# Will this change to a Trainium2 kernel pass its check?

The kernel runs 3 model parts in a row (beit, dsv2, gptneo) on the 8 cores of one Trainium2 chip. It is written with Tile and Bass and kept as a source tree under src/, which a build step joins into one file. The check builds it, runs it in the instruction-level simulator with the race detector on, and compares the outputs with a reference. The source before the change passes.

## The change

~~~diff
--- a/src/beit/norm.py
+++ b/src/beit/norm.py
@@ -1,18 +1,19 @@
 from src.beit.config import D, EPS, KT, OWN, T, TT
 from src.common import norms
-from src.common.banks import TURN, WIDE
+from src.common.banks import TURN
 from src.common.types import ALU, BF
 def run(env):
     nc, sb = env.nc, env.sb
-    for pair in ((0, 1), (2, 3)):
-        for t, (mean, rstd) in zip(pair, norms.rows_mean_rstd(env, [sb[f"beit.in{t}"] for t in pair], D, EPS)):
-            nc.vector.tensor_scalar(sb[f"beit.xn{t}"][:], sb[f"beit.in{t}"][:], mean, rstd, ALU.subtract, ALU.mult)
+    for t in range(TT):
+        ((mean, rstd),) = norms.rows_mean_rstd(env, [sb[f"beit.in{t}"]], D, EPS)
+        nc.vector.tensor_scalar(sb[f"beit.xn{t}"][:], sb[f"beit.in{t}"][:], mean, rstd, ALU.subtract, ALU.mult)
     env.vec.turn("beit")
     for j in range(KT):
-        ps = env.ps.take(WIDE, (T,), BF)
+        ps = env.ps.take(TURN, (T,), BF)
         for t in range(TT):
             nc.tensor.transpose(ps[:, t * 128 : (t + 1) * 128], sb[f"beit.xn{t}"][:, j * 128 : (j + 1) * 128], env.k["eye"])
         env.evac.affine(sb["beit.hT"][:, j, :], ps[:], env.vec("beit.g_a", j), env.vec("beit.b_a", j))
+        yield
 def own(env):
     nc, sb = env.nc, env.sb
     ps = env.ps.take(TURN, (KT, OWN), BF)
--- a/src/beit/plan.py
+++ b/src/beit/plan.py
@@ -5,14 +5,15 @@
 from src.common.types import BF, F32, SHARE
 BUFS = [
     *vectors.bufs("beit", VECTORS, "dsv2.hand"),
-    *(Buf(f"beit.in{t}", (D,), BF, "start", "beit.norm") for t in range(TT)),
-    *(Buf(f"beit.xn{t}", (D,), BF, "beit.norm", "beit.norm") for t in range(TT)),
-    Buf("beit.hT", (KT, T), BF, "beit.norm", "beit.qkv"),
+    *(Buf(f"beit.in{t}", (D,), BF, "start", "beit.qkv") for t in range(TT)),
+    *(Buf(f"beit.xn{t}", (D,), BF, "beit.qkv", "beit.qkv") for t in range(TT)),
+    Buf("beit.hT", (KT, T), BF, "beit.qkv", "beit.qkv"),
     *(Buf(f"beit.w_{n}", (KT, 128), BF, "start", "beit.qkv") for n in "qkv"),
-    Buf("beit.x_own", (D,), BF, "start", "beit.norm", OWN),
-    Buf("beit.base_a", (KT, OWN), F32, "beit.norm", "dsv2.hand"),
+    Buf("beit.x_own", (D,), BF, "beit.qkv", "beit.attention", OWN),
+    Buf("beit.base_a", (KT, OWN), F32, "beit.attention", "dsv2.hand"),
     Buf("beit.qT", (T,), BF, "beit.qkv", "beit.attention"),
     Buf("beit.kT", (T,), BF, "beit.qkv", "beit.attention"),
+    Buf("beit.vT", (T,), BF, "beit.qkv", "beit.attention"),
     Buf("beit.v", (TT, HEADS * DH), BF, "beit.qkv", "beit.attention"),
     Buf("beit.bias", (HEADS, SPAN), BF, "start", "beit.attention"),
     *(Buf(f"beit.p{i}", (T,), BF, "beit.attention", "beit.attention") for i in range(4)),
@@ -38,8 +39,8 @@
     ins = env.ins
     whole = lambda tile: tile[:]
     blocks = lambda ap: ap.rearrange("(j p) n -> p j n", p=128)
-    out = [Load(f"beit.in{t}", whole, ins["beit_x"][t * 128 : (t + 1) * 128, :]) for t in range(TT)]
-    out += vectors.loads("beit", VECTORS, ins)
+    out = [Load(f"beit.in{t}", whole, ins["beit_x"][t * 128 : (t + 1) * 128, :], ("sync", "scalar")[t % 2]) for t in range(TT)]
+    out += vectors.loads("beit", VECTORS, ins, "scalar")
     out += [Load(f"beit.w_{n}", whole, blocks(ins[f"beit_w_{n}"][:, :])) for n in "qkv"]
     out.append(Load("beit.bias", whole, windows(ins["beit_pos_bias"])))
     out.append(Load("beit.w_o", whole, blocks(ins["beit_w_o"][:, :])))
--- a/src/beit/qkv.py
+++ b/src/beit/qkv.py
@@ -1,18 +1,21 @@
 from src.beit.config import KT, SCALE, T, TT
-from src.common.banks import WIDE
-from src.common.matmul import accumulate
-from src.common.types import ACT, ALU
+from src.common.banks import TURN, WIDE
+from src.common.types import ACT, ALU, BF
 def run(env):
     nc, sb, hT = env.nc, env.sb, env.sb["beit.hT"]
-    for n in "qk":
-        ps = env.ps.take(WIDE, (T,))
-        accumulate(nc, ps[:], [(sb[f"beit.w_{n}"][:, j, :], hT[:, j, :]) for j in range(KT)])
-        if n == "q":
-            nc.vector.tensor_scalar(sb["beit.qT"][:], ps[:], env.vec("beit.b_q"), SCALE, ALU.add, ALU.mult)
-        else:
-            nc.scalar.activation(sb["beit.kT"][:], ps[:], ACT.Identity, bias=env.vec("beit.b_k"))
-    ps = env.ps.take(WIDE, (TT, 128))
+    q, k, vT = (env.ps.take(WIDE, (T,)) for _ in range(3))
+    yield
+    for j in range(KT):
+        for ps, n in ((q, "q"), (k, "k"), (vT, "v")):
+            nc.tensor.matmul(ps[:], lhsT=sb[f"beit.w_{n}"][:, j, :], rhs=hT[:, j, :], start=j == 0, stop=j == KT - 1)
+        yield
+    nc.vector.tensor_scalar(sb["beit.qT"][:], q[:], env.vec("beit.b_q"), SCALE, ALU.add, ALU.mult)
+    nc.scalar.activation(sb["beit.kT"][:], k[:], ACT.Identity, bias=env.vec("beit.b_k"))
+    env.evac.copy(sb["beit.vT"][:], vT[:])
+def values(env):
+    nc, sb = env.nc, env.sb
+    ps = env.ps.take(TURN, (TT, 128), BF)
     for t in range(TT):
-        accumulate(nc, ps[:, t, :], [(hT[:, j, t * 128 : (t + 1) * 128], sb["beit.w_v"][:, j, :]) for j in range(KT)])
+        nc.tensor.transpose(ps[:, t, :], sb["beit.vT"][:, t * 128 : (t + 1) * 128], env.k["eye"])
     env.evac.copy(sb["beit.v"][:], ps[:])
 
--- a/src/common/consts.py
+++ b/src/common/consts.py
@@ -2,10 +2,12 @@
 from src.common.types import ALU, AX, BF, F32, P
 COLS = {"eye": P, "flip": P, "turn": P, "mask": P, "ones": P, "fold": 16, "twin": P, "twin_turn": P}
 NEVER = -(2.0**100)
-BUFS = [Buf("const.all", (sum(COLS.values()),), BF, "start", "end"), Buf("const.wide", (P + 1,), F32, "start", "neo.attention")]
+BUFS = [Buf("const.all", (sum(COLS.values()),), BF, "start", "end"), Buf("const.wide", (P + 1,), F32, "start", "neo.attention"), Buf("const.idle", (512,), BF, "start", "end")]
 class Consts:
     def __init__(self, nc, arena):
         self.all, self.start, at = arena["const.all"], {}, 0
+        self.idle = arena["const.idle"]
+        nc.vector.memset(self.idle[:], 0.0)
         for n, c in COLS.items():
             self.start[n], at = at, at + c
         nc.gpsimd.memset(self["eye"], 0.0)
--- a/src/common/stream.py
+++ b/src/common/stream.py
@@ -1,15 +1,26 @@
 from typing import NamedTuple
 from src.common.order import after
-RING = 40
+RING = 64
 PIECE = 1024
+LIMIT, SMALL = 1 << 20, 1 << 16
 class Load(NamedTuple):
     buf: str
     dst: object
     src: object
+    queue: str = "sync"
+class Piece(NamedTuple):
+    buf: str
+    dst: object
+    src: object
+    queue: str
+    bytes: int
 def cut(load, tile):
     dst, n = load.dst(tile), load.src.shape[-1]
     k = next(k for k in range(min(n, PIECE), 0, -1) if n % k == 0)
-    return [(dst[..., c : c + k], load.src[..., c : c + k]) for c in range(0, n, k)]
+    size = 2 * k
+    for s in dst.shape[:-1]:
+        size *= s
+    return [Piece(load.buf, dst[..., c : c + k], load.src[..., c : c + k], load.queue, size) for c in range(0, n, k)]
 class Stream:
     def __init__(self, env, loads):
         self.env, self.waiting, self.turn = env, {}, 0
@@ -20,15 +31,26 @@
         loads = self.waiting.pop(stage, ())
         if not loads:
             return
-        pieces = [(load.buf, dst, src) for load in loads for dst, src in cut(load, self.env.sb[load.buf])]
-        names = list(dict.fromkeys(load.buf for load in loads))
-        assert len(names) <= RING
-        sems = {name: self.sems[(self.turn + i) % RING] for i, name in enumerate(names)}
-        self.turn += len(names)
-        done = {(sems[name], 16 * sum(buf == name for buf, _, _ in pieces)): [self.env.sb[name][:]] for name in names}
+        groups = {}
+        for i, p in enumerate(p for load in loads for p in cut(load, self.env.sb[load.buf])):
+            groups.setdefault((p.buf, i if p.bytes > SMALL else None), []).append(p)
+        assert len(groups) <= RING, f"{stage}: {len(groups)} groups"
+        sems = {key: self.sems[(self.turn + i) % RING] for i, key in enumerate(groups)}
+        self.turn += len(groups)
+        done = {(sems[key], 16 * len(pieces)): [self.env.sb[key[0]][:]] for key, pieces in groups.items()}
         with self.env.tc.tile_critical(name=f"stream_{stage.replace('.', '_')}", done=done) as section:
-            for buf, dst, src in pieces:
-                self.env.nc.sync.dma_start(dst, src).then_inc(sems[buf], 16)
+            self._start(groups, sems)
         if gate is not None:
             after(self.env.tc, section, gate)
+    def _start(self, groups, sems):
+        nc, flying = self.env.nc, []
+        for key, pieces in groups.items():
+            size = sum(p.bytes for p in pieces)
+            while flying and sum(s for s, _, _ in flying) + size > LIMIT:
+                _, sem, value = flying.pop(0)
+                nc.sync.wait_ge(sem, value)
+            for p in pieces:
+                getattr(nc, p.queue).dma_start(p.dst, p.src).then_inc(sems[key], 16)
+            if pieces[0].queue == "sync":
+                flying.append((size, sems[key], 16 * len(pieces)))
 
--- a/src/common/vectors.py
+++ b/src/common/vectors.py
@@ -5,10 +5,10 @@
 def bufs(layer, columns, last):
     n = sum(c[2] for c in columns)
     return [Buf(f"{layer}.vec_rows", (128,), BF, "start", last, n), Buf(f"{layer}.vec", (n,), F32, "start", last)]
-def loads(layer, columns, ins):
+def loads(layer, columns, ins, queue="sync"):
     out, at = [], 0
     for _, source, n in columns:
-        out.append(Load(f"{layer}.vec_rows", lambda tile, at=at, n=n: tile[at : at + n], ins[source][:].rearrange("(j p) -> j p", p=128)))
+        out.append(Load(f"{layer}.vec_rows", lambda tile, at=at, n=n: tile[at : at + n], ins[source][:].rearrange("(j p) -> j p", p=128), queue))
         at += n
     return out
 class Vectors:
--- /dev/null
+++ b/src/common/warm.py
@@ -0,0 +1,7 @@
+from src.common.banks import SMALL
+def spin(env, count, columns=512):
+    ps = env.ps.take(SMALL, (512,))
+    idle = env.k.idle
+    for _ in range(count):
+        env.nc.tensor.matmul(ps[:, :columns], lhsT=idle[:, :128], rhs=idle[:, :columns], start=True, stop=True)
+
--- a/src/dsv2/plan.py
+++ b/src/dsv2/plan.py
@@ -10,7 +10,7 @@
     Buf("dsv2.w_kv", (2, KH, KVW), BF, "start", "dsv2.hand"),
     Buf("dsv2.wf_q", (KH, QW), BF, "beit.ffn", "dsv2.attention"),
     *(Buf(f"dsv2.{n}", (TT, 32), BF, "start", "beit.ffn") for n in ("cos", "sin")),
-    *(Buf(f"dsv2.{n}_own", (32,), BF, "start", "beit.ffn", OWN) for n in ("cos", "sin")),
+    *(Buf(f"dsv2.{n}_own", (32,), BF, "beit.qkv", "beit.ffn", OWN) for n in ("cos", "sin")),
     Buf("dsv2.wide", (TT, 128), BF, "beit.ffn", "beit.ffn"),
     *(Buf(f"dsv2.{n}T", (T,), BF, "beit.ffn", "dsv2.attention") for n in ("cos", "sin")),
     *(Buf(f"dsv2.{n}_ownT", (OWN,), BF, "beit.ffn", "dsv2.hand") for n in ("cos", "sin")),
--- a/src/schedule.py
+++ b/src/schedule.py
@@ -6,7 +6,7 @@
 from src.beit import project as beit_project
 from src.beit import qkv as beit_qkv
 from src.beit.config import ORDER
-from src.common import norms
+from src.common import norms, warm
 from src.common.order import chain, pipeline, weave
 from src.common.order import run as run_all
 from src.common.types import BF, ENG
@@ -27,21 +27,23 @@
 from src.gptneo import project as neo_project
 from src.gptneo import qkv as neo_qkv
 PHASES = [
-    "start", "beit.norm", "beit.qkv", "beit.attention", "beit.ffn", "dsv2.hand", "dsv2.attention", "dsv2.norm",
+    "start", "beit.qkv", "beit.attention", "beit.ffn", "dsv2.hand", "dsv2.attention", "dsv2.norm",
     "dsv2.experts", "neo.cache", "neo.attention", "end",
 ]
 def first_half(env):
     env.phase("start")
-    env.load_own([*beit_plan.own_loads(env), *dsv2_plan.own_loads(env)])
     norms.load_tables(env)
-    env.phase("beit.norm")
-    beit_norm.run(env)
-    beit_norm.own(env)
+    warm.spin(env, 18)
     env.phase("beit.qkv")
     with env.ex.open("beit", [env.sb[n] for n in (*beit_plan.LANDING, *dsv2_plan.HANDED)], 18):
-        beit_qkv.run(env)
+        weave(beit_norm.run(env), beit_qkv.run(env))
+        env.load_own([*beit_plan.own_loads(env), *dsv2_plan.own_loads(env)])
         env.phase("beit.attention")
-        pipeline([beit_attention.run(env, t) for t in ORDER])
+        attention = [beit_attention.run(env, t) for t in ORDER]
+        next(attention[0])
+        beit_qkv.values(env)
+        pipeline(attention)
+        beit_norm.own(env)
         run_all(beit_project.run(env, 0), beit_project.run(env, 1))
         env.tc.no_sync_barrier()
         env.phase("beit.ffn", env.marks["beit.project0"])
~~~

## Review

Nothing has been looked at yet beyond the change itself. The change moves buffer lifetimes, regroups the load semaphores in stream.py and interleaves norm with qkv. Which files make up src/, so that the arena, bank and stream code can be located?

~~~text
$ wc -l src/*
    1 src/NAME
   29 src/beit/attention.py
   21 src/beit/config.py
   26 src/beit/ffn.py
   23 src/beit/finish.py
   23 src/beit/norm.py
   54 src/beit/plan.py
   32 src/beit/project.py
   17 src/beit/qkv.py
  206 src/build.py
   56 src/common/arena.py
   14 src/common/banks.py
   33 src/common/consts.py
   15 src/common/env.py
   17 src/common/evac.py
   25 src/common/exchange.py
    4 src/common/matmul.py
   43 src/common/norms.py
   24 src/common/order.py
    7 src/common/reduce.py
   17 src/common/softmax.py
   33 src/common/stream.py
   12 src/common/types.py
   34 src/common/vectors.py
   27 src/dsv2/attention.py
   16 src/dsv2/config.py
   31 src/dsv2/experts.py
   18 src/dsv2/finish.py
   30 src/dsv2/fold.py
   49 src/dsv2/hand.py
   18 src/dsv2/lift.py
   74 src/dsv2/plan.py
   30 src/dsv2/project.py
   21 src/dsv2/query.py
   31 src/gptneo/attention.py
   12 src/gptneo/cache.py
   10 src/gptneo/config.py
   22 src/gptneo/finish.py
   10 src/gptneo/norm.py
   44 src/gptneo/plan.py
   11 src/gptneo/project.py
   13 src/gptneo/qkv.py
   31 src/main.py
   86 src/schedule.py
 1350 total
~~~

The listing gave the files, among them src/common/arena.py, banks.py, env.py and order.py; src/common/warm.py is new in the change. How does the arena place buffers by phase, and what does it assert?

~~~text
$ cat -n src/common/arena.py | sed -n '1,56p'
1	from random import Random
2	from typing import NamedTuple
3	from src.common.types import F32, P
4	ALIGN = 64
5	class Buf(NamedTuple):
6	    name: str
7	    shape: tuple
8	    dtype: object
9	    first: str
10	    last: str
11	    rows: int = P
12	    @property
13	    def bytes(self):
14	        n = 4 if self.dtype == F32 else 2
15	        for s in self.shape:
16	            n *= s
17	        return -(-n // ALIGN) * ALIGN
18	def fit(order, spans):
19	    offsets, done = {}, []
20	    for b in order:
21	        lo, hi = spans[b.name]
22	        taken = sorted((offsets[o.name], offsets[o.name] + o.bytes) for o in done if spans[o.name][0] <= hi and lo <= spans[o.name][1])
23	        spot = 0
24	        for start, end in taken:
25	            if spot + b.bytes <= start:
26	                break
27	            spot = max(spot, end)
28	        offsets[b.name] = spot
29	        done.append(b)
30	    return offsets, max(offsets[b.name] + b.bytes for b in order)
31	def place(bufs, stages, tries=60):
32	    at = {name: i for i, name in enumerate(stages)}
33	    spans = {b.name: (at[b.first], at[b.last]) for b in bufs}
34	    assert len(spans) == len(bufs), "two buffers of one name"
35	    assert all(lo <= hi for lo, hi in spans.values()), "a span that ends before it begins"
36	    life = {b.name: spans[b.name][1] - spans[b.name][0] + 1 for b in bufs}
37	    draw, best = Random(1), None
38	    for n in range(tries):
39	        blur = 0 if n < 2 else 1.5
40	        weight = {b.name: b.bytes * (life[b.name] if n else 1) * 2 ** draw.uniform(-blur, blur) for b in bufs}
41	        found = fit(sorted(bufs, key=lambda b: (-weight[b.name], b.name)), spans)
42	        if best is None or found[1] < best[1]:
43	            best = found
44	    return best
45	class Arena:
46	    def __init__(self, pool, bufs, stages):
47	        self.pool, self.bufs, self.made = pool, {b.name: b for b in bufs}, {}
48	        self.offsets, self.used = place(bufs, stages)
49	        self.at, self.now = {name: i for i, name in enumerate(stages)}, 0
50	    def __getitem__(self, name):
51	        b = self.bufs[name]
52	        assert self.at[b.first] <= self.now <= self.at[b.last], f"{name} used outside {b.first}..{b.last}"
53	        if name not in self.made:
54	            label = name.replace(".", "_")
55	            self.made[name] = self.pool.tile([b.rows, *b.shape], b.dtype, name=label, tag=label, offset=self.offsets[name])
56	        return self.made[name]
~~~

The file list shows a small module for banks. What does each line of src/common/banks.py hold?

~~~text
$ grep -rnE . src/common/banks.py
1:from src.common.types import F32, P
2:BANK = 2048
3:WIDE = (0, 1, 2)
4:TURN = (3, 4)
5:SMALL = (5, 6, 7)
6:class Banks:
7:    def __init__(self, pool):
8:        self.pool, self.count, self.turn = pool, 0, {}
9:    def take(self, ring, shape, dtype=F32, rows=P):
10:        i = self.turn.get(ring, 0)
11:        self.turn[ring] = (i + 1) % len(ring)
12:        self.count += 1
13:        label = f"bank{ring[i]}_{self.count}"
14:        return self.pool.tile([rows, *shape], dtype, name=label, tag=label, offset=ring[i] * BANK)
~~~

banks.py shows rings of 3, 2 and 3 banks, with fixed offsets. The file list names src/common/order.py with 24 lines. How do weave, pipeline and chain order the generators?

~~~text
$ cat -n src/common/order.py | sed -n '1,24p'
1	from concourse import mybir
2	SYNC, LATER = (
3	    mybir.DependencyInfo(c, mybir.DependencyReason.DATA) for c in (mybir.DependencyClass.Sync, mybir.DependencyClass.NoSync)
4	)
5	def after(tc, late, early, info=SYNC):
6	    tc.add_manual_dep(late, early.ins.name, info)
7	def run(*threads):
8	    for thread in threads:
9	        for _ in thread:
10	            pass
11	def pipeline(threads, lag=1):
12	    active, threads, step = [], list(threads), 0
13	    while active or threads:
14	        if threads and step % lag == 0:
15	            active.insert(0, threads.pop(0))
16	        active = [t for t in active if next(t, active) is not active]
17	        step += 1
18	def weave(*threads):
19	    active = list(threads)
20	    while active:
21	        active = [t for t in active if next(t, active) is not active]
22	def chain(*threads):
23	    for thread in threads:
24	        yield from thread
~~~

The arena places by phase span. What loads and buffers does beit/plan.py hold, and which of them are landing tiles for the exchange?

~~~text
$ cat -n src/beit/plan.py | sed -n '1,54p'
1	from src.beit.config import D, DH, FF, GROUPS, HEADS, KT, MT, OWN, SPAN, T, TT, VECTORS
2	from src.common import vectors
3	from src.common.arena import Buf
4	from src.common.stream import Load
5	from src.common.types import BF, F32, SHARE
6	BUFS = [
7	    *vectors.bufs("beit", VECTORS, "dsv2.hand"),
8	    *(Buf(f"beit.in{t}", (D,), BF, "start", "beit.norm") for t in range(TT)),
9	    *(Buf(f"beit.xn{t}", (D,), BF, "beit.norm", "beit.norm") for t in range(TT)),
10	    Buf("beit.hT", (KT, T), BF, "beit.norm", "beit.qkv"),
11	    *(Buf(f"beit.w_{n}", (KT, 128), BF, "start", "beit.qkv") for n in "qkv"),
12	    Buf("beit.x_own", (D,), BF, "start", "beit.norm", OWN),
13	    Buf("beit.base_a", (KT, OWN), F32, "beit.norm", "dsv2.hand"),
14	    Buf("beit.qT", (T,), BF, "beit.qkv", "beit.attention"),
15	    Buf("beit.kT", (T,), BF, "beit.qkv", "beit.attention"),
16	    Buf("beit.v", (TT, HEADS * DH), BF, "beit.qkv", "beit.attention"),
17	    Buf("beit.bias", (HEADS, SPAN), BF, "start", "beit.attention"),
18	    *(Buf(f"beit.p{i}", (T,), BF, "beit.attention", "beit.attention") for i in range(4)),
19	    *(Buf(f"beit.pT{i}", (HEADS, TT, 128), BF, "beit.attention", "beit.attention") for i in range(2)),
20	    Buf("beit.mix", (TT, 128), BF, "beit.attention", "beit.attention"),
21	    Buf("beit.w_o", (8, D), BF, "start", "dsv2.hand"),
22	    Buf("beit.x2T", (KT, OWN), F32, "beit.attention", "dsv2.hand"),
23	    Buf("beit.base_m", (KT, OWN), F32, "beit.attention", "dsv2.hand"),
24	    *(Buf(f"beit.h2T{g}", (KT, (b - a) * SHARE), BF, "beit.attention", "dsv2.hand") for g, (a, b) in enumerate(GROUPS)),
25	    Buf("beit.w_up", (KT, FF), BF, "start", "dsv2.hand"),
26	    *(Buf(f"beit.hid{i}", (MT, 128), BF, "beit.ffn", "dsv2.hand") for i in range(2)),
27	    Buf("beit.w_down", (MT, D), BF, "start", "dsv2.hand"),
28	    Buf("beit.part", (TT, D), BF, "beit.ffn", "dsv2.hand"),
29	    Buf("beit.yT", (TT, KT, SHARE), BF, "beit.ffn", "dsv2.norm"),
30	    Buf("beit.y_flat", (KT, OWN), BF, "dsv2.norm", "dsv2.norm"),
31	    Buf("beit.y_rows", (D,), BF, "dsv2.norm", "neo.cache", OWN),
32	    Buf("beit.mix_all", (TT, 128), BF, "beit.qkv", "dsv2.hand"),
33	    *(Buf(f"beit.h2T_all{g}", (8, KT, (b - a) * SHARE), BF, "beit.qkv", "dsv2.hand") for g, (a, b) in enumerate(GROUPS)),
34	    Buf("beit.parts", (TT, D), BF, "beit.qkv", "dsv2.hand"),
35	]
36	LANDING = ("beit.mix_all", "beit.h2T_all0", "beit.h2T_all1", "beit.parts")
37	def loads(env):
38	    ins = env.ins
39	    whole = lambda tile: tile[:]
40	    blocks = lambda ap: ap.rearrange("(j p) n -> p j n", p=128)
41	    out = [Load(f"beit.in{t}", whole, ins["beit_x"][t * 128 : (t + 1) * 128, :]) for t in range(TT)]
42	    out += vectors.loads("beit", VECTORS, ins)
43	    out += [Load(f"beit.w_{n}", whole, blocks(ins[f"beit_w_{n}"][:, :])) for n in "qkv"]
44	    out.append(Load("beit.bias", whole, windows(ins["beit_pos_bias"])))
45	    out.append(Load("beit.w_o", whole, blocks(ins["beit_w_o"][:, :])))
46	    out.append(Load("beit.w_up", whole, blocks(ins["beit_w_up"][:, :])))
47	    out.append(Load("beit.w_down", whole, blocks(ins["beit_w_down"][:, :])))
48	    return out
49	def own_loads(env):
50	    own = env.ins["beit_x"][:, :].rearrange("(a s t) d -> s a t d", a=TT, s=8)
51	    return [("beit.x_own", TT, own)]
52	def windows(bias):
53	    ap = bias[:, :]
54	    return type(ap)(ap.tensor, ap.offset, [[1, 128], [1023, HEADS], [1, SPAN]])
~~~

The change calls next on the first attention generator before the values step. Which tiles does beit/attention.py read before its first yield, and which bank does it take?

~~~text
$ cat -n src/beit/attention.py | sed -n '1,29p'
1	from src.beit.config import DH, HEADS, T, TT
2	from src.common import softmax
3	from src.common.banks import SMALL, TURN, WIDE
4	from src.common.matmul import accumulate
5	from src.common.types import ALU, BF
6	def run(env, t):
7	    nc, sb = env.nc, env.sb
8	    here, start, pT = slice(t * 128, (t + 1) * 128), 384 - 128 * t, sb[f"beit.pT{t % 2}"]
9	    lanes = [slice(h * DH, (h + 1) * DH) for h in range(HEADS)]
10	    ps, inverse = [sb[f"beit.p{(2 * t + h) % 4}"] for h in range(HEADS)], []
11	    for h in range(HEADS):
12	        s = env.ps.take(WIDE, (T,))
13	        accumulate(nc, s[:], [
14	            (env.k["flip"], sb["beit.bias"][:, h, start : start + T]),
15	            (sb["beit.qT"][lanes[h], here], sb["beit.kT"][lanes[h], :]),
16	        ])
17	        inverse.append(softmax.weights(env, ps[h][:], s[:]))
18	    yield
19	    turned = env.ps.take(TURN, (HEADS, TT, 128), BF)
20	    for h in range(HEADS):
21	        for r in range(TT):
22	            nc.tensor.transpose(turned[:, h, r, :], ps[h][:, r * 128 : (r + 1) * 128], env.k["eye"])
23	        nc.scalar.copy(pT[:, h], turned[:, h])
24	    yield
25	    mix = env.ps.take(SMALL, (128,))
26	    for h in range(HEADS):
27	        accumulate(nc, mix[:, lanes[h]], [(pT[:, h, r, :], sb["beit.v"][:, r, lanes[h]]) for r in range(TT)])
28	        nc.vector.tensor_scalar(sb["beit.mix"][:, t, lanes[h]], mix[:, lanes[h]], inverse[h], None, ALU.mult)
29	    env.ex.swap(sb["beit.mix_all"][:, t], sb["beit.mix"][:, t], "R (S t) c -> S (R t) c")
~~~

Which loads and spans does src/dsv2/plan.py add to the stages?

~~~text
$ cat -n src/dsv2/plan.py | sed -n '1,74p'
1	from src.common import vectors
2	from src.common.arena import Buf
3	from src.common.stream import Load
4	from src.common.types import BF, F32, SHARE
5	from src.dsv2.hand import BLOCKS
6	from src.dsv2.config import D, EXPERT, HEADS, HID, KH, KL, KT, KVW, LIFTW, MT, OWN, QW, SHARED, T, TT, VECTORS
7	BUFS = [
8	    *vectors.bufs("dsv2", VECTORS, "dsv2.norm"),
9	    Buf("dsv2.w_q", (2, KH, QW), BF, "start", "beit.ffn"),
10	    Buf("dsv2.w_kv", (2, KH, KVW), BF, "start", "dsv2.hand"),
11	    Buf("dsv2.wf_q", (KH, QW), BF, "beit.ffn", "dsv2.attention"),
12	    *(Buf(f"dsv2.{n}", (TT, 32), BF, "start", "beit.ffn") for n in ("cos", "sin")),
13	    *(Buf(f"dsv2.{n}_own", (32,), BF, "start", "beit.ffn", OWN) for n in ("cos", "sin")),
14	    Buf("dsv2.wide", (TT, 128), BF, "beit.ffn", "beit.ffn"),
15	    *(Buf(f"dsv2.{n}T", (T,), BF, "beit.ffn", "dsv2.attention") for n in ("cos", "sin")),
16	    *(Buf(f"dsv2.{n}_ownT", (OWN,), BF, "beit.ffn", "dsv2.hand") for n in ("cos", "sin")),
17	    Buf("dsv2.latT_own", (TT, BLOCKS, SHARE), BF, "dsv2.hand", "dsv2.attention"),
18	    Buf("dsv2.qT", (HEADS, T), BF, "dsv2.attention", "dsv2.attention"),
19	    *(Buf(f"dsv2.q_raw{i}", (128,), BF, "dsv2.attention", "dsv2.attention") for i in range(2)),
20	    *(Buf(f"dsv2.q_norm{i}", (128,), F32, "dsv2.attention", "dsv2.attention") for i in range(2)),
21	    *(Buf(f"dsv2.q_sin{i}", (128,), F32, "dsv2.attention", "dsv2.attention") for i in range(2)),
22	    Buf("dsv2.q_rotT", (T,), BF, "dsv2.attention", "dsv2.attention"),
23	    Buf("dsv2.w_lift", (KL, LIFTW), BF, "start", "dsv2.attention"),
24	    *(Buf(f"dsv2.lat_flat{i}", (KL, 128), BF, "dsv2.attention", "dsv2.attention") for i in range(2)),
25	    Buf("dsv2.kT", (HEADS, T), BF, "dsv2.attention", "dsv2.attention"),
26	    Buf("dsv2.k_rotT", (T,), BF, "dsv2.attention", "dsv2.attention"),
27	    Buf("dsv2.v", (TT, 256), BF, "dsv2.attention", "dsv2.attention"),
28	    *(Buf(f"dsv2.p{i}", (T,), BF, "dsv2.attention", "dsv2.attention") for i in range(4)),
29	    *(Buf(f"dsv2.pT{i}", (HEADS, TT, 128), BF, "dsv2.attention", "dsv2.attention") for i in range(2)),
30	    Buf("dsv2.mixT", (TT, HEADS, 128), BF, "dsv2.attention", "dsv2.attention"),
31	    Buf("dsv2.w_o", (2, D), BF, "start", "dsv2.attention"),
32	    *(Buf(f"dsv2.part{i}", (D,), BF, "dsv2.attention", "neo.attention") for i in range(2)),
33	    Buf("dsv2.x2T", (TT, KT, SHARE), F32, "dsv2.norm", "end"),
34	    Buf("dsv2.h2T", (TT, KT, SHARE), BF, "dsv2.norm", "dsv2.experts"),
35	    Buf("dsv2.gate", (T,), BF, "start", "neo.cache"),
36	    Buf("dsv2.gate_mixed", (T,), BF, "start", "neo.cache"),
37	    Buf("dsv2.w_gate", (KT, HID), BF, "beit.ffn", "neo.cache"),
38	    Buf("dsv2.w_up", (KT, HID), BF, "dsv2.hand", "neo.cache"),
39	    *(Buf(f"dsv2.silu{i}", (128,), BF, "dsv2.experts", "neo.attention") for i in range(3)),
40	    *(Buf(f"dsv2.hid{i}", (MT, 128), BF, "dsv2.experts", "neo.attention") for i in range(2)),
41	    Buf("dsv2.w_down", (MT, D), BF, "dsv2.norm", "neo.attention"),
42	    Buf("dsv2.yT", (TT, KT, SHARE), BF, "dsv2.experts", "end"),
43	    Buf("dsv2.y_rows", (D,), BF, "dsv2.experts", "end", SHARE),
44	    Buf("dsv2.hT", (TT, 8, KH, SHARE), BF, "beit.qkv", "dsv2.attention"),
45	    Buf("dsv2.latT", (TT, 8, BLOCKS, SHARE), BF, "beit.qkv", "dsv2.attention"),
46	    Buf("dsv2.parts", (TT, D), BF, "dsv2.attention", "end"),
47	    Buf("dsv2.h2T_all", (TT, 8, KT, SHARE), BF, "dsv2.attention", "neo.cache"),
48	]
49	HANDED = ("dsv2.hT", "dsv2.latT")
50	LANDING = ("dsv2.parts", "dsv2.h2T_all")
51	def loads(env):
52	    ins = env.ins
53	    whole = lambda tile: tile[:]
54	    blocks = lambda ap: ap.rearrange("(j p) n -> p j n", p=128)
55	    halves = lambda ap: ap.rearrange("(h j p) n -> p h j n", h=2, p=128)
56	    out = vectors.loads("dsv2", VECTORS, ins)
57	    out += [Load(f"dsv2.{n}", whole, ins[f"dsv2_{n}"][:, :].rearrange("(a p) c -> p a c", p=128)) for n in ("cos", "sin")]
58	    out += [Load(f"dsv2.w_{n}", lambda tile, h=h: tile[:, h], halves(ins[f"dsv2_w_{n}"][:, :])[:, h]) for n in ("kv", "q") for h in (0, 1)]
59	    out.append(Load("dsv2.w_lift", whole, blocks(ins["dsv2_w_lift"][:, :])))
60	    out.append(Load("dsv2.w_o", whole, blocks(ins["dsv2_w_o"][:, :])))
61	    gates = ins["dsv2_gates"][:, :].rearrange("t x -> (t x)")
62	    out.append(Load("dsv2.gate", whole, gates.partition_broadcast(128)))
63	    out.append(Load("dsv2.gate_mixed", lambda tile: tile[:64, :], gates.partition_broadcast(64)))
64	    for n, shared in (("gate", "sg"), ("up", "su")):
65	        out.append(Load(f"dsv2.w_{n}", lambda tile: tile[:, :, :EXPERT], blocks(ins[f"dsv2_w_{n}"][0])))
66	        out.append(Load(f"dsv2.w_{n}", lambda tile: tile[:, :, EXPERT:], blocks(ins[f"dsv2_w_{shared}"][:, :])))
67	    down, shared, full = ins["dsv2_w_down"][0], ins["dsv2_w_sd"][:, :], EXPERT // 128
68	    out.append(Load("dsv2.w_down", lambda tile: tile[:, :full, :], blocks(down[: full * 128])))
69	    out.append(Load("dsv2.w_down", lambda tile: tile[:64, full, :], down[full * 128 :]))
70	    out.append(Load("dsv2.w_down", lambda tile: tile[64:, full, :], shared[:64]))
71	    out.append(Load("dsv2.w_down", lambda tile: tile[: SHARED - 64, full + 1, :], shared[64:]))
72	    return out
73	def own_loads(env):
74	    return [(f"dsv2.{n}_own", TT, env.ins[f"dsv2_{n}"][:, :].rearrange("(a s t) c -> s a t c", a=TT, s=8)) for n in ("cos", "sin")]
~~~

The count of groups also depends on src/gptneo/plan.py. Which loads and spans does it add to the stages?

~~~text
$ cat -n src/gptneo/plan.py | sed -n '1,44p'
1	from src.common import vectors
2	from src.common.arena import Buf
3	from src.common.stream import Load
4	from src.common.types import BF, F32
5	from src.gptneo.config import B, D, DH, HEADS, KT, PAIRS, PAST, VECTORS
6	BUFS = [
7	    *vectors.bufs("neo", VECTORS, "neo.cache"),
8	    Buf("neo.k_past", (B, HEADS, DH), BF, "dsv2.norm", "dsv2.experts"),
9	    Buf("neo.kT", (HEADS, B, PAST), BF, "dsv2.experts", "neo.attention"),
10	    *(Buf(f"neo.w_{n}", (KT, HEADS * DH), BF, "neo.cache", "neo.attention") for n in "qkv"),
11	    Buf("neo.v_past", (B, HEADS, DH), BF, "neo.cache", "neo.attention"),
12	    Buf("neo.w_o", (HEADS, D), BF, "neo.attention", "neo.attention"),
13	    Buf("neo.b_o", (D,), BF, "neo.cache", "end", B),
14	    Buf("neo.xT", (KT, B), BF, "neo.cache", "neo.attention"),
15	    Buf("neo.hT", (KT, B), BF, "neo.cache", "neo.attention"),
16	    Buf("neo.q", (PAIRS,), BF, "neo.attention", "neo.attention"),
17	    Buf("neo.kv", (2, PAIRS), F32, "neo.attention", "neo.attention"),
18	    Buf("neo.qk", (PAIRS,), F32, "neo.attention", "neo.attention"),
19	    Buf("neo.s", (PAIRS,), F32, "neo.attention", "neo.attention"),
20	    Buf("neo.p", (PAST + 1,), F32, "neo.attention", "neo.attention", PAIRS),
21	    Buf("neo.p_new", (PAIRS,), BF, "neo.attention", "neo.attention", PAIRS),
22	    Buf("neo.pT", (PAIRS,), BF, "neo.attention", "neo.attention"),
23	    Buf("neo.new", (PAIRS,), F32, "neo.attention", "neo.attention"),
24	    Buf("neo.mixT", (PAIRS,), BF, "neo.attention", "neo.attention"),
25	    Buf("neo.part", (D,), BF, "neo.attention", "end", B),
26	    Buf("neo.base", (D,), F32, "neo.attention", "end", B),
27	    Buf("neo.y", (D,), BF, "neo.attention", "end", B),
28	    Buf("neo.res", (8, KT, B), BF, "dsv2.attention", "neo.cache"),
29	    Buf("neo.x_parts", (D,), BF, "dsv2.attention", "neo.cache"),
30	    Buf("neo.parts", (D,), BF, "dsv2.attention", "end"),
31	]
32	LANDING = ("neo.res", "neo.x_parts", "neo.parts")
33	def loads(env):
34	    ins = env.ins
35	    whole = lambda tile: tile[:]
36	    blocks = lambda ap: ap.rearrange("(j p) n -> p j n", p=128)
37	    cache = lambda ap: ap.rearrange("b h r e -> r b h e")
38	    out = vectors.loads("neo", VECTORS, ins)
39	    out += [Load("neo.k_past", whole, cache(ins["gptneo_k_past"][:, :, :, :]))]
40	    out += [Load(f"neo.w_{n}", whole, blocks(ins[f"gptneo_w_{n}"][:, :])) for n in "qkv"]
41	    out.append(Load("neo.v_past", whole, cache(ins["gptneo_v_past"][:, :, :, :])))
42	    out.append(Load("neo.w_o", whole, blocks(ins["gptneo_w_o"][:, :])))
43	    out.append(Load("neo.b_o", whole, ins["gptneo_b_o"][:].partition_broadcast(B)))
44	    return out
~~~

Semaphore questions remain open. Which limits on semaphores and tile_critical sections do the documentation pages give?

~~~text
$ grep -rnE 'tile_critical|alloc_semaphore|done=' docs
(library or docs, not printed)
~~~

The grep pointed to docs/trainium-docs/programming-models/02-tile.md lines 118 to 173. By its visible lines, a tile listed under more than one key of done counts as done with only when every one of those keys has been reached, and done values count from section entry. Do raw waits within the body also count from entry, and how may two engines start DMAs?

~~~text
$ cat -n docs/trainium-docs/programming-models/02-tile.md | sed -n '116,176p'
(library or docs, not printed)
~~~

By the page, a constant wait_ge of the body on a listed semaphore gets the count at entry added, an increment of a listed semaphore waits until the count of the previous section is complete, and all keys of one tile count. The order of base_a matters now that own follows the attention. What does src/beit/project.py read, write and send?

~~~text
$ cat -n src/beit/project.py | sed -n '1,32p'
1	from src.beit.config import D, EPS, GROUPS, KT
2	from src.common import norms
3	from src.common.banks import SMALL, TURN
4	from src.common.matmul import accumulate
5	from src.common.types import ALU, BF, F32, SHARE
6	def run(env, group):
7	    nc, sb, (first, last) = env.nc, env.sb, GROUPS[group]
8	    own, blocks = slice(first * SHARE, last * SHARE), last - first
9	    n = blocks * SHARE
10	    x2, h2T = sb["beit.x2T"][:, :, own], sb[f"beit.h2T{group}"]
11	    spread = lambda name: env.vec.spread(f"beit.{name}", n)
12	    turned = env.ps.take(TURN, (blocks, 8, SHARE), BF)
13	    for t in range(blocks):
14	        nc.tensor.transpose(turned[:, t], sb["beit.mix_all"][:, first + t], env.k["eye"])
15	    mix = env.work.tile([128, 8, blocks, SHARE], BF, name="mixT")
16	    bias = env.vec("beit.b_v").unsqueeze(2).to_broadcast([128, 8, SHARE])
17	    for t in range(blocks):
18	        env.marks[f"beit.project{group}"] = nc.vector.tensor_tensor(mix[:, :, t], turned[:, t], bias, ALU.add)
19	    yield
20	    ps = env.ps.take(SMALL, (KT, n))
21	    for m in range(KT):
22	        accumulate(nc, ps[:, m, :], [(sb["beit.w_o"][:, r, m * 128 : (m + 1) * 128], mix[:, r]) for r in range(8)])
23	    nc.vector.tensor_tensor(x2, ps[:], spread("ls_a"), ALU.mult)
24	    nc.vector.tensor_tensor(x2, x2, sb["beit.base_a"][:, :, own], ALU.add)
25	    rounded = env.work.tile([128, KT, n], BF, name="rounded")
26	    nc.scalar.copy(rounded[:], x2)
27	    yield
28	    yield from norms.columns_layer_norm(env, h2T[:], x2, rounded[:], D, EPS, spread("g_m"), spread("b_m"))
29	    env.ex.gather(sb[f"beit.h2T_all{group}"][:], h2T[:], "R p j t -> S p R j t")
30	    both = env.small.tile([128, KT], F32, name="bias_scale")
31	    nc.vector.tensor_tensor(both[:], env.vec("beit.b_down"), env.vec("beit.ls_m"), ALU.mult)
32	    nc.vector.tensor_tensor(sb["beit.base_m"][:, :, own], x2, both[:].unsqueeze(2).to_broadcast([128, KT, n]), ALU.add)
~~~

beit/project.py line 24 reads base_a after own has been traced. The semaphore ring grows from 40 to 64 handles. How many semaphores can a kernel allocate beside those of Tile, and how many bytes may the SBUF pools take, by the pages in docs?

~~~text
$ grep -rnE '[0-9]+ semaphores|semaphores? (limit|run out|left)|out of semaphores|19[26] ?Ki?B|20[0-9] ?KiB|per partition.*(SBUF|usable)' docs
(library or docs, not printed)
~~~

The grep found 208 KiB usable per partition (memories/01-sbuf.md line 22). It did not show the semaphore supply. Two hazards stay open: SBUF packing and the semaphore supply for 64 handles. Does the check accept the changed kernel?

## Verdict

1. Loads get a semaphore per large piece, and SP waits in the body. 02-tile.md lines 147, 157: for a tile listed under more than one key of done, all keys count; an increment of a listed semaphore waits for the previous section's count, and the body's own constant wait_ge on it gets the count at entry added. SP issues each piece before waiting on it.
2. Norm and qkv are woven. weave (order.py 18-21) runs norm first, so hT block j is traced before its matmuls. q, k and vT hold banks 0-2; norm takes 3-4, spin takes 5. Attention takes WIDE after their last readers.
3. values precedes the pipeline; attention.py reads beit.v after its second yield, line 27.
4. x_own, xn, in and hT live in beit.qkv together with the landing tiles; arena.py line 22 keeps overlapping spans apart. No span in the three plans ends at start.
5. own writes base_a before project.py line 24 reads it.
6. vT is rounded to BF, as v was.
7. Open: SBUF. const.idle adds 1024 bytes against about 208 KiB usable (01-sbuf.md line 22); the placed total was not seen. It likely fits.
8. Open: semaphores. RING is 64 and the collective takes 18; the supply was not found. It is likely enough.
9. The two open points weigh most; the likely outcome is a pass.

Forecast: passes.

## The check

~~~text
tile_stack_beit_dsv2_gptneo.py: 43 modules, 1225 lines
Relative error of output 0 in the simulator: 3.434e-03
Relative error of output 1 in the simulator: 5.876e-03
Relative error of output 2 in the simulator: 6.497e-03
1 passed
~~~

## What the pass rests on

The check passed, with relative errors of 3.434e-03, 5.876e-03 and 6.497e-03. The change splits one tile over several semaphores, each listed in done, so a reader must wait for all of them. What are the exact lines of the changed src/common/stream.py that list them?

~~~text
$ cat -n src/common/stream.py | sed -n '22,56p'
22	        size *= s
23	    return [Piece(load.buf, dst[..., c : c + k], load.src[..., c : c + k], load.queue, size) for c in range(0, n, k)]
24	class Stream:
25	    def __init__(self, env, loads):
26	        self.env, self.waiting, self.turn = env, {}, 0
27	        self.sems = [env.tc.alloc_semaphore(f"stream{i}") for i in range(RING)]
28	        for load in loads:
29	            self.waiting.setdefault(env.sb.bufs[load.buf].first, []).append(load)
30	    def issue(self, stage, gate=None):
31	        loads = self.waiting.pop(stage, ())
32	        if not loads:
33	            return
34	        groups = {}
35	        for i, p in enumerate(p for load in loads for p in cut(load, self.env.sb[load.buf])):
36	            groups.setdefault((p.buf, i if p.bytes > SMALL else None), []).append(p)
37	        assert len(groups) <= RING, f"{stage}: {len(groups)} groups"
38	        sems = {key: self.sems[(self.turn + i) % RING] for i, key in enumerate(groups)}
39	        self.turn += len(groups)
40	        done = {(sems[key], 16 * len(pieces)): [self.env.sb[key[0]][:]] for key, pieces in groups.items()}
41	        with self.env.tc.tile_critical(name=f"stream_{stage.replace('.', '_')}", done=done) as section:
42	            self._start(groups, sems)
43	        if gate is not None:
44	            after(self.env.tc, section, gate)
45	    def _start(self, groups, sems):
46	        nc, flying = self.env.nc, []
47	        for key, pieces in groups.items():
48	            size = sum(p.bytes for p in pieces)
49	            while flying and sum(s for s, _, _ in flying) + size > LIMIT:
50	                _, sem, value = flying.pop(0)
51	                nc.sync.wait_ge(sem, value)
52	            for p in pieces:
53	                getattr(nc, p.queue).dma_start(p.dst, p.src).then_inc(sems[key], 16)
54	            if pieces[0].queue == "sync":
55	                flying.append((size, sems[key], 16 * len(pieces)))
~~~

The tiles dsv2.w_q, dsv2.w_kv and dsv2.w_o take more than one load or piece in src/dsv2/plan.py. Which lines of src/dsv2 read them, and by which engine?

~~~text
$ grep -rnE 'dsv2\.w_(q|kv|o|down)|w_\{' src/dsv2
src/dsv2/experts.py:23:    part, hid, w = sb[f"dsv2.part{a % 2}"], sb[f"dsv2.hid{a % 2}"], sb["dsv2.w_down"]
src/dsv2/hand.py:9:    nc, sb, w = env.nc, env.sb, env.sb["dsv2.w_kv"]
src/dsv2/project.py:11:        accumulate(nc, ps[:], [(sb["dsv2.mixT"][:, a, h, :], sb["dsv2.w_o"][:, h, c : c + 512]) for h in range(HEADS)])
src/dsv2/plan.py:9:    Buf("dsv2.w_q", (2, KH, QW), BF, "start", "beit.ffn"),
src/dsv2/plan.py:10:    Buf("dsv2.w_kv", (2, KH, KVW), BF, "start", "dsv2.hand"),
src/dsv2/plan.py:31:    Buf("dsv2.w_o", (2, D), BF, "start", "dsv2.attention"),
src/dsv2/plan.py:41:    Buf("dsv2.w_down", (MT, D), BF, "dsv2.norm", "neo.attention"),
src/dsv2/plan.py:58:    out += [Load(f"dsv2.w_{n}", lambda tile, h=h: tile[:, h], halves(ins[f"dsv2_w_{n}"][:, :])[:, h]) for n in ("kv", "q") for h in (0, 1)]
src/dsv2/plan.py:60:    out.append(Load("dsv2.w_o", whole, blocks(ins["dsv2_w_o"][:, :])))
src/dsv2/plan.py:65:        out.append(Load(f"dsv2.w_{n}", lambda tile: tile[:, :, :EXPERT], blocks(ins[f"dsv2_w_{n}"][0])))
src/dsv2/plan.py:66:        out.append(Load(f"dsv2.w_{n}", lambda tile: tile[:, :, EXPERT:], blocks(ins[f"dsv2_w_{shared}"][:, :])))
src/dsv2/plan.py:68:    out.append(Load("dsv2.w_down", lambda tile: tile[:, :full, :], blocks(down[: full * 128])))
src/dsv2/plan.py:69:    out.append(Load("dsv2.w_down", lambda tile: tile[:64, full, :], down[full * 128 :]))
src/dsv2/plan.py:70:    out.append(Load("dsv2.w_down", lambda tile: tile[64:, full, :], shared[:64]))
src/dsv2/plan.py:71:    out.append(Load("dsv2.w_down", lambda tile: tile[: SHARED - 64, full + 1, :], shared[64:]))
src/dsv2/fold.py:6:    raw, out = sb["dsv2.w_q"], sb["dsv2.wf_q"]
~~~

src/schedule.py calls the tables and run functions of dsv2_fold at the entry of beit.ffn. What does src/dsv2/fold.py read from the query weights, and what ordered waits come before that read?

~~~text
$ cat -n src/dsv2/fold.py | sed -n '1,30p'
1	from src.common.banks import TURN
2	from src.common.types import ALU, BF
3	from src.dsv2.config import HEADS, KH, NOPE, OWN, ROPE, T, TT
4	def run(env):
5	    nc, sb = env.nc, env.sb
6	    raw, out = sb["dsv2.w_q"], sb["dsv2.wf_q"]
7	    for j in range(KH):
8	        nc.scalar.mul(raw[:, 1, j, :], raw[:, 1, j, :], env.vec("dsv2.g_a", KH + j))
9	        lo, hi = (raw[:, half, j, :].rearrange("p (h c) -> p h c", h=HEADS) for half in (0, 1))
10	        for part in (slice(0, NOPE), slice(NOPE, NOPE + ROPE)):
11	            at, n = HEADS * part.start, HEADS * (part.stop - part.start)
12	            to = out[:, j, at : at + n].rearrange("p (h c) -> p h c", h=HEADS)
13	            nc.vector.scalar_tensor_tensor(to, lo[:, :, part], env.vec("dsv2.g_a", j), hi[:, :, part], ALU.mult, ALU.add)
14	def tables(env):
15	    nc, sb = env.nc, env.sb
16	    nc.vector.memset(sb["dsv2.gate_mixed"][64:, :], 1.0)
17	    for name, signs in (("cos", (1.0, 1.0)), ("sin", (-1.0, 1.0))):
18	        wide = sb["dsv2.wide"]
19	        ps = env.ps.take(TURN, (T,), BF)
20	        spread(nc, wide[:], sb[f"dsv2.{name}"][:], signs)
21	        for a in range(TT):
22	            nc.tensor.transpose(ps[:, 128 * a : 128 * a + 128], wide[:, a, :], env.k["eye"])
23	        nc.vector.tensor_copy(sb[f"dsv2.{name}T"][:], ps[:])
24	        ps = env.ps.take(TURN, (OWN,), BF)
25	        spread(nc, wide[:OWN, 0, :], sb[f"dsv2.{name}_own"][:], signs)
26	        nc.tensor.transpose(ps[:], wide[:OWN, 0, :], env.k["eye"][:OWN, :OWN])
27	        nc.vector.tensor_copy(sb[f"dsv2.{name}_ownT"][:], ps[:])
28	def spread(nc, out, table, signs):
29	    for c in range(4):
30	        nc.vector.tensor_scalar(out[..., 32 * c : 32 * c + 32], table, signs[c % 2], None, ALU.mult)
~~~

fold.py line 8 showed ScalarE reading the second half of dsv2.w_q, loaded by its own group (plan.py line 58). The patch lists each tile under its first group only. Does the check then report a race on a later piece?

stream.py line 40 lists a tile under the semaphore of every one of its groups, so a reader waits for all pieces. In the patch later groups keep their increments and values but list no tile. The second half of dsv2.w_q has its own DMA, and fold.py line 8 multiplies that half in place on ScalarE. Tile should then add the wait for the first half's semaphore and none for the second, unless another wait covers it. The second half of dsv2.w_kv and the later pieces of dsv2.w_o and dsv2.w_down lose their listing too.

~~~diff
--- a/src/common/stream.py
+++ b/src/common/stream.py
@@ -37,7 +37,10 @@
         assert len(groups) <= RING, f"{stage}: {len(groups)} groups"
         sems = {key: self.sems[(self.turn + i) % RING] for i, key in enumerate(groups)}
         self.turn += len(groups)
-        done = {(sems[key], 16 * len(pieces)): [self.env.sb[key[0]][:]] for key, pieces in groups.items()}
+        first = {}
+        for key in groups:
+            first.setdefault(key[0], key)
+        done = {(sems[key], 16 * len(pieces)): [self.env.sb[key[0]][:]] if first[key[0]] == key else [] for key, pieces in groups.items()}
         with self.env.tc.tile_critical(name=f"stream_{stage.replace('.', '_')}", done=done) as section:
             self._start(groups, sems)
         if gate is not None:
~~~

Data race: the build succeeds and the race detector stops the run with RaceCondition between a stream DMA and a reader or writer of a later piece, likely dsv2.w_q's second half.

~~~text
tile_stack_beit_dsv2_gptneo.py: 43 modules, 1228 lines
E   concourse.bass_interp.WorkerRaceCondition: Worker process crashed during simulation: 2 (exit code 1), 4 (exit code 1)
E   Worker 2 raised bass_rust.RaceCondition: Single-core race (core 1)
E   READ(neo_w_o_3116) without proper synchronization with prior op WRITE(neo_w_o_3116) that updates stream44 to 16, but this READ only waited on stream44 >= 0. The prior op is SDMA packets on HWDGE queue of SP (qSPDynamicHW) engines 0,1,2,3,4,5,6,7,8,9,10,11,12,13,14,15 (#47 on engine 0).
E   Prior Instruction I-3120 :  SP DMACopy out=[dt.bfloat16@neo_w_o_3116_set+1024:[[4096, 128], [2048, 2], [1, 1024]]] in=[dt.bfloat16@gptneo_w_o_set+1024:[[2048, 128], [262144, 2], [1, 1024]]] queue=qSPDynamicHW mode=Copy oob_is_err=True cce_op=AluOpType.bypass single_packet=False ant_dge_precooked=True  update:S[stream44]+=16 layer=timed_kernel
E   Current Instruction I-3369 :  PE Matmult out=[dt.float32@bank1_170_3368_set:[[512, 16], [1, 512]]] in=[dt.bfloat16@neo_w_o_3116_set+1024:[[4096, 128], [1, 512]], dt.bfloat16@neo_mixT_3357_set:[[32, 128], [1, 16]]] start_tensor_calc=True stop_tensor_calc=False tile_size=(128, 32) tile_position=(0, 0) ldweights=False  layer=timed_kernel
E   Prior WRITE AP: PhysicalAccessPattern(ap=[[4096, 128], [2048, 2], [1, 1024]], offset=1024, dtype=dt.bfloat16, dynamic_ap_info=None, memref='neo_w_o_3116', memsetref='neo_w_o_3116_set', shape_register=None, bass_ap=None)
E   Current READ AP: PhysicalAccessPattern(ap=[[4096, 128], [1, 512]], offset=1024, dtype=dt.bfloat16, dynamic_ap_info=None, memref='neo_w_o_3116', memsetref='neo_w_o_3116_set', shape_register=None, bass_ap=None)
E   Shadow view of prior WRITE:1974
E   Shadow view of current READ:2155
E   Prior Instruction Traceback:
E     File "test_sim_stack_beit_dsv2_gptneo.py", line 1161, in test_tile_stack_beit_dsv2_gptneo
E       _rtest()
E     File "test_sim_stack_beit_dsv2_gptneo.py", line 867, in test_tile_stack_beit_dsv2_gptneo
E       _ret = tile_stack_beit_dsv2_gptneo_kernel(tc, ins, outs)
E     File "src/main.py:31, in tile_stack_beit_dsv2_gptneo_kernel
E       schedule__run(env)
E     File "src/schedule.py:88, in schedule__run
E       schedule__second_half(env)
E     File "src/schedule.py:82, in schedule__second_half
E       env.phase("neo.attention")
E     File "src/common/env.py:9, in phase
E       self.stream.issue(name, gate)
E     File "src/common/stream.py:45, in issue
E       self._start(groups, sems)
E     File "src/common/stream.py:56, in _start
E       getattr(nc, p.queue).dma_start(p.dst, p.src).then_inc(sems[key], 16)
E   Current Instruction Traceback:
E     File "test_sim_stack_beit_dsv2_gptneo.py", line 1161, in test_tile_stack_beit_dsv2_gptneo
E       _rtest()
E     File "test_sim_stack_beit_dsv2_gptneo.py", line 867, in test_tile_stack_beit_dsv2_gptneo
E       _ret = tile_stack_beit_dsv2_gptneo_kernel(tc, ins, outs)
E     File "src/main.py:31, in tile_stack_beit_dsv2_gptneo_kernel
E       schedule__run(env)
E     File "src/schedule.py:88, in schedule__run
E       schedule__second_half(env)
E     File "src/schedule.py:83, in schedule__second_half
E       common_order__run(gptneo_qkv__run(env), F(2), gptneo_attention__run(env), gptneo_project__run(env), D(1))
E     File "src/common/order.py:9, in common_order__run
E       for _ in thread:
E     File "src/gptneo/project.py:8, in gptneo_project__run
...
E     File "src/common/matmul.py:4, in common_matmul__accumulate
E       nc.tensor.matmul(out, lhsT=lhsT, rhs=rhs, start=i == 0, stop=i == len(pairs) - 1)
E   caused by RuntimeError: in instruction I-3369: OpDebugInfo(OpDebugInfoData { op_name: None, tensorizer_id: None, filename: Some("tile_stack_beit_dsv2_gptneo.py"), lineno: Some(293), bass_funcname: Some("common_matmul__accumulate"), kernel_name: Some("test_tile_stack_beit_dsv2_gptneo:timed_kernel"), 
E   (The other workers' errors are in this exception's `raised`, and on stderr.)
1 failed
~~~

## Why

In src/common/stream.py the changed kernel gives each piece above 65,536 bytes a semaphore of its own within a stage, and line 40 lists the tile under the semaphore of each of its groups. With that listing the check passed. With later groups listing no tile, the run stopped with RaceCondition: a PE Matmult read neo.w_o at offset 1024 having waited only for stream44 >= 0, while the SP DMA that wrote those bytes updates stream44 to 16. The runs do not isolate the woven norm and qkv, the moved lifetimes, the second DMA queue or the waits on SP.

In these runs the kernel held where done listed each streamed tile under every semaphore that its pieces increment, and raced where later groups of a tile listed nothing.

Read before the verdict: src/common/arena.py:1-56, src/common/order.py:1-24, src/beit/plan.py:1-54, src/beit/attention.py:1-29, src/dsv2/plan.py:1-74, src/gptneo/plan.py:1-44, docs/trainium-docs/programming-models/02-tile.md:116-176, src/beit/project.py:1-32.
